# Will this change to a Trainium2 kernel pass its check?

The kernel runs 3 model parts in a row (gemma, jetmoe, whisper) on the 8 cores of one Trainium2 chip. It is written with Tile and Bass and kept as a source tree under src/, which a build step joins into one file. The check builds it, runs it in the instruction-level simulator with the race detector on, and compares the outputs with a reference. The source before the change passes.

## The change

~~~diff
--- a/src/common/plan.py
+++ b/src/common/plan.py
@@ -12,10 +12,10 @@
 _GEMMA = _stack(
     0,
     {
-        "hid0": 18432,
-        "hid1": 18432,
-        "hid2": 18432,
-        "hid3": 18432,
+        "x": 18432,
+        "xT": 18432,
+        "qkv": 18432,
+        "mixT": 18432,
         "wo": 9216,
         "h2": 18432,
         "wr": 9216,
@@ -28,6 +28,9 @@
     },
 )
 _ALL = {"const": (_end(_GEMMA, "gates"), 1568)}
+_GEMMA["hid"] = (_GEMMA["x"][0], 9216)
+_GEMMA["parts"] = (_end(_GEMMA, "hid"), 9216)
+_GEMMA["landed"] = _GEMMA["h2"]
 _GEMMA["w1_down"] = (_GEMMA["w1"][0], 8064)
 _GEMMA["rows"] = (_GEMMA["w2"][0], 18432)
 _GEMMA["mine"] = (_end(_GEMMA, "rows"), 4736)
@@ -35,14 +38,14 @@
     spans = [(_GEMMA[name][0] + offset + 8192 * i, 8192) for name, offset, count in places for i in range(count)]
     return {f"slot{i}": span for i, span in enumerate(spans)}
 _JETMOE = {
-    **_slots(("w1", 8064, 2), ("wr", 0, 1), ("hid0", 0, 2), ("hid1", 0, 2), ("hid2", 0, 2), ("hid3", 0, 2)),
+    **_slots(("xT", 0, 6), ("w1", 8064, 2), ("wr", 0, 1), ("x", 0, 2)),
     "shared": (_GEMMA["work"][0], 16896),
     "early": (_GEMMA["work"][0] + 16896, 5504),
     "gates": _GEMMA["gates"],
-    "route": (_GEMMA["h2"][0], 4512),
-    "hidden": (_GEMMA["h2"][0], 3200),
+    "route": (_GEMMA["mixT"][0] + 12288, 4512),
+    "hidden": (_GEMMA["mixT"][0] + 12288, 3200),
     "zeros": (_GEMMA["wr"][0] + 8192, 1024),
-    "hs_all": (_GEMMA["hid3"][0] + 16384, 11264),
+    "hs_all": (_GEMMA["mixT"][0] + 16384, 11264),
     "arrive": (_GEMMA["h2"][0], 8192),
     "near": (_GEMMA["h2"][0] + 8192, 10240),
     "xT": (_GEMMA["w0"][0], 16384),
@@ -52,7 +55,7 @@
     "temp": (_GEMMA["mine"][0], 3584),
     "keep": _GEMMA["keep"],
     "send": (_GEMMA["work"][0], 8192),
-    "dense_a": (_GEMMA["hid3"][0] + 16384, 11264),
+    "dense_a": (_GEMMA["mixT"][0] + 16384, 11264),
     "dense_b": (_GEMMA["rows"][0], 11264),
     "dense_w": (_GEMMA["h2"][0], 18432),
 }
@@ -65,13 +68,13 @@
     "load3": _on("shared", 8192, 8704),
     "keep": _on("keep", 0, 4288),
     "temp": _on("temp", 0, 3584),
-    "w_mid": _on("slot5", 0, 18432),
-    "w_up": _on("slot7", 0, 18432),
-    "w_down": _on("slot3", 0, 18432),
+    "w_mid": _on("slot0", 0, 18432),
+    "w_up": _on("slot0", 18432, 18432),
+    "w_down": _on("slot0", 36864, 16384),
     "memT": _on("slot9", 0, 16384),
     "kv": _on("routed", 0, 16384),
-    "land": _on("slot0", 0, 16384),
-    "small": _on("slot2", 0, 8192),
+    "land": _on("slot6", 0, 16384),
+    "small": _on("slot8", 0, 8192),
     "residual": _on("early", 0, 5504),
     "late1": _on("rows", 0, 12288),
     "residual2": _on("rows", 12288, 3968),
@@ -104,13 +107,14 @@
         "w_gate_section": (0, 2, 4),
         "w_up_section": (1, 3, 5),
         "y2": (6, 7),
+        "y2_sum": (1, 3, 1, 0),
     },
     "jetmoe": {
         "route": 5,
         "weigh": 4,
         "all": tuple(range(N_BANKS)),
         "x_turned": (6, 0),
-        "shared": (0, 0, 6, 0),
+        "shared": (6, 0, 6, 0),
         "shared_turned": (6, 7),
         "shared_rows": (6, 7),
         "gathered": (1, 2, 3, 4, 5, 7),
--- a/src/gemma/config.py
+++ b/src/gemma/config.py
@@ -7,6 +7,8 @@
 COLS = D // N_CORES
 FF = 9216
 FC = FF // N_CORES
+THIRD = D // 3
+CHUNK = D // 6
 NG = 3
 EPS = 1e-6
 ROOT_D = 1.0 / 48.0
@@ -24,7 +26,7 @@
         "g_m": (EIGHT,),
         "w_gate": (None, EIGHT),
         "w_up": (None, EIGHT),
-        "w_down": (None, EIGHT),
+        "w_down": (EIGHT, None),
         "g_m2": (EIGHT,),
     }
 
--- a/src/gemma/down.py
+++ b/src/gemma/down.py
@@ -1,19 +1,28 @@
 from src.common.exchange import slots
 from src.common.handover import store_on_root
-from src.common.matmul import accumulate, scaled_sum
+from src.common.matmul import accumulate, copy, scaled_sum
 from src.common.norms import square_sum
-from src.common.types import ALU, P, SP
-from src.gemma.config import COLS, D, NG, ROOT_D
+from src.common.types import ACT, ALU, DVE, P, SP
+from src.gemma.config import CHUNK, COLS, D, N_CORES, NG, ROOT_D, THIRD
 from src.gemma.oproj import scale
-ORDER = [(r, g, j) for some in (range(6), (6, 7)) for g in range(NG) for r in some for j in range(3)]
+UNITS = [(g, j) for g in range(NG) for j in range(3)]
 def down(k, t):
-    nc, y = k.nc, k.map.bank("y2", [P, COLS], turn=t)
-    pairs = [(k.hid[t, g][:, r, j, :], k.w_down[9 * r + 3 * g + j]) for r, g, j in ORDER]
-    half = len(pairs) // 2
-    k.half_product = accumulate(nc, y[:], pairs[:half], last=False)
-    yield
-    k.last_product = accumulate(nc, y[:], pairs[half:], first=False)
-    yield
+    nc, part = k.nc, k.parts[t % 2]
+    if t > 1:
+        k.ex_out.release(part)
+    for c in range(D // CHUNK):
+        ps = k.map.bank("y2", [P, CHUNK], turn=c)
+        third, at = divmod(CHUNK * c, THIRD)
+        w = k.w_down[len(UNITS) * third : len(UNITS) * (third + 1)]
+        accumulate(nc, ps[:], [(k.hid[t, g][:, j, :], w[n][:, at : at + CHUNK]) for n, (g, j) in enumerate(UNITS)])
+        copy(nc, (DVE, ACT)[c % 2], part[:, CHUNK * c : CHUNK * c + CHUNK], ps[:])
+        if c == D // CHUNK - 1:
+            shares = part[:].rearrange("p (s c) -> p s c", s=N_CORES)
+            k.ex_out.everyone(k.landed[t][:], shares, rearrange="R p S c -> S p R c").wait()
+        yield
+def sum_shares(k, t):
+    nc, y = k.nc, k.map.bank("y2_sum", [P, COLS], turn=t)
+    accumulate(nc, y[:], [(k.const.ident[:], k.landed[t][:, r, :]) for r in range(N_CORES)])
     square_sum(nc, y[:], k.mine[t][:, 2:3], k.junk[:], ROOT_D)
     nc.vector.tensor_tensor(out=k.y2[t % 2][:], in0=y[:], in1=k.g_m2[:], op=ALU.mult)
 def output_columns(k, t):
--- a/src/gemma/loads.py
+++ b/src/gemma/loads.py
@@ -1,7 +1,7 @@
 import concourse.bass as bass
 from src.common.stream import Load, as_row, by_partition, by_tile, in_steps, whole
 from src.common.types import N_CORES, P
-from src.gemma.config import COLS, D
+from src.gemma.config import COLS, D, FC, THIRD
 def load_gain(k):
     k.stream.aside(k.nc.scalar, [(k.ga_raw[:], by_partition(k.ins["g_a"]))])
 def load_columns(k):
@@ -40,19 +40,19 @@
     src = src.rearrange("R (p j) c -> p R j c", j=2)
     cuts = [(slice(r, r + step), j) for r in range(0, N_CORES, step) for j in range(2)]
     return Load([w], [(dst[:, rs, j, :], src[:, rs, j, :]) for rs, j in cuts])
-def load_gate_up(k, g, after):
+def load_gate_up(k, g, step, after=None, window=()):
     k.map.free(f"w{g}")
     for name in ("w_gate", "w_up"):
         k.w_all[name, g] = k.map.tile(f"w{g}", f"{name}{g}", [P, 16, 384])
-    k.stream.section(f"gemma_gate_up{g}", [main_rows(k, name, g, 8) for name in ("w_gate", "w_up")], after=after)
+    loads = [main_rows(k, name, g, step) for name in ("w_gate", "w_up")]
+    k.stream.section(f"gemma_gate_up{g}", loads, after, window)
 def load_down(k, region, count, old=None):
     k.map.free(old or region)
-    rows = k.ins["w_down"].rearrange("(n i p) c -> n p i c", p=P, i=2)
+    rows = k.ins["w_down"].rearrange("(n p) c -> n p c", p=P)
     loads = []
     for _ in range(count):
-        n = len(k.w_down) // 2
-        w = k.map.tile(region, f"w_down{n}", [P, 2, COLS])
-        k.w_down += [w[:, 0, :], w[:, 1, :]]
-        loads.append(whole(w, rows[n]))
+        third, n = divmod(len(k.w_down), FC // P)
+        k.w_down.append(k.map.tile(region, f"w_down{third}_{n}", [P, THIRD]))
+        loads.append(whole(k.w_down[-1], rows[n, :, THIRD * third : THIRD * (third + 1)]))
     k.stream.section(f"gemma_down{len(k.w_down)}", loads)
 
--- a/src/gemma/mlp.py
+++ b/src/gemma/mlp.py
@@ -1,4 +1,3 @@
-from src.common.exchange import slots
 from src.common.matmul import accumulate
 from src.common.steps import critical, gated
 from src.common.types import AF, P
@@ -19,13 +18,13 @@
         accumulate(nc, ps[name][:, j, :], hidden_pairs(k, name, g, t, j))
         if m % 2:
             yield
-    r2, h = spread_scale(k, t), k.hid_mine[n % len(k.hid_mine)]
+    r2, h = spread_scale(k, t), k.hid[t, g]
     scratch = k.gate[:], k.gelu[i][:], k.up[i][:]
     gated(nc, AF.Gelu_apprx_tanh, h[:], ps["w_gate"][:], ps["w_up"][:], r2, scratch)
 def gate_up_pipeline(k, g, t, n):
     nc, i, (pe, dve, act) = k.nc, n % 2, k.sems.steps()
     ps = {name: k.map.bank(name + "_section", [P, 3, P], turn=n) for name in NAMES}
-    gelu, up, h = k.gelu[i], k.up[i], k.hid_mine[n % len(k.hid_mine)]
+    gelu, up, h = k.gelu[i], k.up[i], k.hid[t, g]
     read = [*(k.w_all[name, g] for name in NAMES), *k.w_rest.values(), k.h_main[t], k.h_rest[t]]
     done = {
         (pe, 2): read,
@@ -42,7 +41,4 @@
             last.then_inc(pe, 1)
         scratch = k.gate[:], gelu[:], up[:]
         gated(nc, AF.Gelu_apprx_tanh, h[:], ps["w_gate"][:], ps["w_up"][:], r2, scratch, (pe, dve, act))
-def send_hidden(k, g, t, n):
-    src = k.hid_mine[n % len(k.hid_mine)]
-    k.ex_hid.everyone(k.hid[t, g][:], src[:], **slots(2)).wait()
 
--- a/src/gemma/order_attention.py
+++ b/src/gemma/order_attention.py
@@ -98,7 +98,7 @@
     residual(k, 1)
     run(o3)
     mlp_input(k, 1)
-    load_gate_up(k, 1, k.last_x1T)
+    load_gate_up(k, 1, 2, k.last_x1T, [(3, 3)])
 def attention_half(k):
     for part in (begin, project, attention, output):
         part(k)
--- a/src/gemma/order_mlp.py
+++ b/src/gemma/order_mlp.py
@@ -1,13 +1,12 @@
 from src.common.order import run
 from src.gemma.config import NT
-from src.gemma.down import down, output_columns
+from src.gemma.down import down, output_columns, sum_shares
 from src.gemma.loads import load_down, load_gate_up
-from src.gemma.mlp import gate_up, gate_up_pipeline, send_hidden
+from src.gemma.mlp import gate_up, gate_up_pipeline
 from src.gemma.oproj import mlp_input, mlp_scale, residual, share
-from src.gemma.plan import place_hidden
+from src.gemma.plan import place_hidden, place_output
 def first_units(k):
-    k.hid = {}
-    place_hidden(k, range(3))
+    place_hidden(k)
     s0, s1, s2, s3 = (mlp_scale(k, t) for t in range(NT))
     u0, u1, u2, u3 = (gate_up(k, 0, t, t) for t in range(NT))
     share(k, 3, "y")
@@ -32,57 +31,45 @@
     run(u1)
     run(u2, 3)
     run(s2, 1)
-    place_hidden(k, (3,))
-    k.ex.settle()
-    k.ex_hid = k.net.open(k.hid.values(), sends=12, lanes=5)
-    load_gate_up(k, 2, None)
-    load_down(k, "wo", 8)
-    send_hidden(k, 0, 0, 0)
-    send_hidden(k, 0, 1, 1)
+    load_gate_up(k, 2, 8)
+    load_down(k, "wo", 6)
     run(u3, 1)
     run(s2)
     run(u2)
-    send_hidden(k, 0, 2, 2)
     run(u3, 1)
     run(s3, 1)
     run(u3, 1)
     run(s3)
     run(u3)
-    send_hidden(k, 0, 3, 3)
-def other_units(k, g):
+def other_units(k, g, beside=None):
     if g == 1:
-        load_down(k, "w0", 21)
+        load_down(k, "w0", 16)
+    if beside:
+        beside()
     for t in range(NT):
-        n = NT * g + t
-        if n >= len(k.hid_mine):
-            k.ex_hid.release(k.hid_mine[n % len(k.hid_mine)])
-        gate_up_pipeline(k, g, t, n)
-        send_hidden(k, g, t, n)
+        gate_up_pipeline(k, g, t, NT * g + t)
     if g == 1:
-        load_down(k, "w1_down", 7, "w1")
-def down_tile(k, t, between=None):
+        load_down(k, "w1_down", 5, "w1")
+def begin_down(k):
+    k.ex.settle()
+    place_output(k)
+def down_tile(k, t):
     steps = down(k, t)
+    run(steps, 2)
+    if t > 1:
+        output_columns(k, t - 2)
+    run(steps, 1)
+    if t:
+        sum_shares(k, t - 1)
     run(steps, 1)
     if t:
         share(k, t - 1, "z")
-    if t == 3:
-        output_columns(k, 1)
-    if between:
-        between()
-    run(steps, 1)
-    if t == 2:
-        output_columns(k, 0)
     run(steps)
-    if t == 0:
-        k.ex_hid.settle()
-        k.ex.settle()
-        k.map.free("work")
-    k.map.free(f"hid{t}")
     if t == NT - 1:
-        k.map.free("wo", "w0", "w1_down")
+        k.map.free("hid", "wo", "w0", "w1_down")
 def last_share(k):
     share(k, NT - 1, "z")
 def end(k):
     k.ex_out.settle()
-    k.map.free("keep", "mine")
+    k.map.free("keep", "mine", "parts", "landed")
 
--- a/src/gemma/plan.py
+++ b/src/gemma/plan.py
@@ -5,10 +5,10 @@
     m: Space = k.map
     k.ga_raw = m.tile("work", "ga_raw", [P, KD])
     k.rot_raw = m.tile("w1", "rot_raw", [P, 2, NT, P])
-    k.x = [m.tile("hid0", f"x{t}", [P, D]) for t in range(NT)]
-    k.wq = m.tile("hid2", "wq", [P, KD, HD])
-    k.wk = m.tile("hid2", "wk", [P, KD, P])
-    k.wv = m.tile("hid2", "wv", [P, KD, P])
+    k.x = [m.tile("x", f"x{t}", [P, D]) for t in range(NT)]
+    k.wq = m.tile("qkv", "wq", [P, KD, HD])
+    k.wk = m.tile("qkv", "wk", [P, KD, P])
+    k.wv = m.tile("qkv", "wv", [P, KD, P])
     k.wo = m.tile("wo", "wo", [P, 16, COLS])
     k.xs = m.tile("work", "xs", [P, NT, COLS])
     k.g2_raw = m.tile("w1", "g2_raw", [1, 2, COLS])
@@ -20,8 +20,8 @@
         k.w_all[name, 0] = m.tile("w0", f"{name}0", [P, 16, 384])
 def place_attention(k):
     m = k.map
-    k.xT = [m.tile("hid1", f"xT{u}", [P, KD, 256]) for u in range(2)]
-    k.mixT = [m.tile("hid3", f"mixT{t}", [P, N_CORES, 2, P]) for t in range(NT)]
+    k.xT = [m.tile("xT", f"xT{u}", [P, KD, 256]) for u in range(2)]
+    k.mixT = [m.tile("mixT", f"mixT{t}", [P, N_CORES, 2, P]) for t in range(NT)]
     k.cs = m.tile("w1", "cs", [P, 3, T])
     k.rot = m.tile("w1", "rot", [P, 2, NT, P])
     k.k_mine = [m.tile("w2", f"k_mine{u}", [P, 256]) for u in range(2)]
@@ -58,19 +58,19 @@
     k.gate = m.tile("work", "gate", [P, 3, P], F32)
     k.gelu = [m.tile("work", f"gelu{i}", [P, 3, P]) for i in range(2)]
     k.up = [m.tile("work", f"up{i}", [P, 3, P]) for i in range(2)]
-    k.hid_mine = [m.tile("work", f"hid_mine{i}", [P, 3, P]) for i in range(5)]
 def open_early(k):
     landing = [*k.k_raw, *k.v, *k.mixT, *k.rows.values(), *k.h_main, *k.h_rest]
     k.ex = k.net.open(landing, sends=24, lanes=6)
-def place_hidden(k, tiles):
-    for t in tiles:
-        k.map.free(f"hid{t}")
-        k.hid.update({(t, g): k.map.tile(f"hid{t}", f"hid{t}{g}", [P, N_CORES, 3, P]) for g in range(NG)})
+def place_hidden(k):
+    k.map.free("x", "xT", "qkv", "mixT")
+    k.hid = {(t, g): k.map.tile("hid", f"hid{t}{g}", [P, 3, P]) for t in range(NT) for g in range(NG)}
 def place_output(k):
     m = k.map
-    m.free("h2", "w2", "wr")
+    m.free("h2", "w2", "wr", "work")
+    k.parts = [m.tile("parts", f"part{i}", [P, D]) for i in range(2)]
+    k.landed = [m.tile("landed", f"landed{t}", [P, N_CORES, COLS]) for t in range(NT)]
     k.y2 = [m.tile("mine", f"y2_{i}", [P, COLS], F32) for i in range(2)]
     k.row["z"], k.rows["z"] = (m.tile("mine", name, [P, P], F32) for name in ("row_z", "rows_z"))
     k.out_all = [m.tile("rows", f"out{t}", [P, N_CORES, COLS]) for t in range(NT)]
-    k.ex_out = k.net.open([k.rows["z"], *k.out_all], sends=8, lanes=8)
+    k.ex_out = k.net.open([k.rows["z"], *k.out_all, *k.landed], sends=12, lanes=8)
 
--- a/src/jetmoe/config.py
+++ b/src/jetmoe/config.py
@@ -27,7 +27,7 @@
 N_PIECES = ND * F // PIECE
 BLOCKS_PER_PIECE = PIECE // P
 RING = 11
-EARLY = 5
+EARLY = 9
 BLOCKS_BEFORE = 11
 GROUPS = ((0, 6), (6, 4), (10, 3), (13, 3))
 N_GROUPS = len(GROUPS)
--- a/src/schedule.py
+++ b/src/schedule.py
@@ -2,9 +2,8 @@
 from src.common.order import Warm, look_back
 from src.gemma.config import NT
 from src.gemma.order_attention import attention_half
-from src.gemma.down import output_columns, store as store_gemma
-from src.gemma.plan import place_output
-from src.gemma.order_mlp import down_tile, end as end_gemma, first_units, last_share, other_units
+from src.gemma.down import output_columns, store as store_gemma, sum_shares
+from src.gemma.order_mlp import begin_down, down_tile, end as end_gemma, first_units, last_share, other_units
 from src.jetmoe.combine import store, sum_batch
 from src.jetmoe.config import D as D_JETMOE, EARLY, LAST, OWN, RING, TB, batch_columns
 from src.jetmoe.loads import load_gates, load_ring, weight_pieces
@@ -22,48 +21,49 @@
     self_attention, spread_vectors,
 )
 from src.whisper.plan import open_exchange, place_first, place_late, place_middle, place_small, place_x
-def early_pieces(j, end, after=None):
+def early_pieces(j, end):
     first = len(j.ring.slots)
     add_slots(j, end)
-    load_ring(j, first, end, window=2, after=after)
+    load_ring(j, first, end, window=2)
 def gemma(g, j):
     attention_half(g)
     place_gates(j)
     load_gates(j)
     first_units(g)
-    other_units(g, 1)
-    other_units(g, 2)
-def gemma_to_jetmoe(g, j):
-    place_output(g)
-    j.x = in_place(g.out_all, D_JETMOE)
     j.pieces = weight_pieces(j.ins)
     place_ring(j)
-    down_tile(g, 0)
-    early_pieces(j, 3, g.half_product)
+    other_units(g, 1, lambda: early_pieces(j, 6))
+    other_units(g, 2, lambda: early_pieces(j, 8))
+def gemma_to_jetmoe(g, j):
+    begin_down(g)
+    j.x = in_place(g.out_all, D_JETMOE)
     first_part(j)
     early_pieces(j, EARLY)
+    down_tile(g, 0)
+    second_part(j)
     down_tile(g, 1)
-    second_part(j)
+    third_part(j)
     down_tile(g, 2)
-    third_part(j)
-    down_tile(g, 3, lambda: fourth_part(j))
+    fourth_part(j)
+    down_tile(g, 3)
     begin_start(j)
     load_slots_in_use(j)
-    last_share(g)
     turn_half(j, 0, 0)
     gather(j, 0)
+    turn_half(j, 0, 1)
     output_columns(g, 2)
-    turn_half(j, 0, 1)
+    turn_half(j, 1, 0)
+    sum_shares(g, 3)
     gather(j, 1)
-    turn_half(j, 1, 0)
+    last_share(g)
+    turn_half(j, 1, 1)
+    shared_tile(j, 0)
+    gather(j, 2)
     output_columns(g, 3)
     load_flag(j)
     place_last_bank(j)
-    turn_half(j, 1, 1)
-    shared_tile(j, 0)
-    gather(j, 2)
+    shared_tile(j, 1)
     turn_half(j, 2, 0)
-    shared_tile(j, 1)
     turn_half(j, 2, 1)
     end_gemma(g)
 def jetmoe(g, j, w):
~~~

## Review

The diff replaces the gemma hidden-state exchange by partial down products that are exchanged afterwards, and it moves many regions in src/common/plan.py. Nothing has been read yet. Which regions, offsets and bank tables does src/common/plan.py hold before the change?

~~~text
$ cat -n src/common/plan.py | sed -n '1,80p'
1	SBUF_BYTES = 212_832
2	BANK_BYTES = 2048
3	N_BANKS = 8
4	def _stack(base, sizes):
5	    spans = {}
6	    for name, size in sizes.items():
7	        spans[name] = (base, size)
8	        base += size
9	    return spans
10	def _end(spans, name):
11	    return sum(spans[name])
12	_GEMMA = _stack(
13	    0,
14	    {
15	        "hid0": 18432,
16	        "hid1": 18432,
17	        "hid2": 18432,
18	        "hid3": 18432,
19	        "wo": 9216,
20	        "h2": 18432,
21	        "wr": 9216,
22	        "w0": 24576,
23	        "w1": 24576,
24	        "w2": 24576,
25	        "work": 22400,
26	        "keep": 4288,
27	        "gates": 256,
28	    },
29	)
30	_ALL = {"const": (_end(_GEMMA, "gates"), 1568)}
31	_GEMMA["w1_down"] = (_GEMMA["w1"][0], 8064)
32	_GEMMA["rows"] = (_GEMMA["w2"][0], 18432)
33	_GEMMA["mine"] = (_end(_GEMMA, "rows"), 4736)
34	def _slots(*places):
35	    spans = [(_GEMMA[name][0] + offset + 8192 * i, 8192) for name, offset, count in places for i in range(count)]
36	    return {f"slot{i}": span for i, span in enumerate(spans)}
37	_JETMOE = {
38	    **_slots(("w1", 8064, 2), ("wr", 0, 1), ("hid0", 0, 2), ("hid1", 0, 2), ("hid2", 0, 2), ("hid3", 0, 2)),
39	    "shared": (_GEMMA["work"][0], 16896),
40	    "early": (_GEMMA["work"][0] + 16896, 5504),
41	    "gates": _GEMMA["gates"],
42	    "route": (_GEMMA["h2"][0], 4512),
43	    "hidden": (_GEMMA["h2"][0], 3200),
44	    "zeros": (_GEMMA["wr"][0] + 8192, 1024),
45	    "hs_all": (_GEMMA["hid3"][0] + 16384, 11264),
46	    "arrive": (_GEMMA["h2"][0], 8192),
47	    "near": (_GEMMA["h2"][0] + 8192, 10240),
48	    "xT": (_GEMMA["w0"][0], 16384),
49	    "routed": (_GEMMA["w0"][0], 16384),
50	    "rows": (_GEMMA["w0"][0] + 16384, 16256),
51	    "sg": (_GEMMA["rows"][0], 14784),
52	    "temp": (_GEMMA["mine"][0], 3584),
53	    "keep": _GEMMA["keep"],
54	    "send": (_GEMMA["work"][0], 8192),
55	    "dense_a": (_GEMMA["hid3"][0] + 16384, 11264),
56	    "dense_b": (_GEMMA["rows"][0], 11264),
57	    "dense_w": (_GEMMA["h2"][0], 18432),
58	}
59	def _on(name, offset, size):
60	    return (_JETMOE[name][0] + offset, size)
61	_WHISPER = {
62	    "x": (_end(_JETMOE, "temp"), 2560),
63	    "load1": _on("sg", 0, 18432),
64	    "load2": _on("hs_all", 0, 11264),
65	    "load3": _on("shared", 8192, 8704),
66	    "keep": _on("keep", 0, 4288),
67	    "temp": _on("temp", 0, 3584),
68	    "w_mid": _on("slot5", 0, 18432),
69	    "w_up": _on("slot7", 0, 18432),
70	    "w_down": _on("slot3", 0, 18432),
71	    "memT": _on("slot9", 0, 16384),
72	    "kv": _on("routed", 0, 16384),
73	    "land": _on("slot0", 0, 16384),
74	    "small": _on("slot2", 0, 8192),
75	    "residual": _on("early", 0, 5504),
76	    "late1": _on("rows", 0, 12288),
77	    "residual2": _on("rows", 12288, 3968),
78	    "late2": _on("arrive", 0, 8192),
79	}
80	PLAN = {"all": _ALL, "gemma": _GEMMA, "jetmoe": _JETMOE, "whisper": _WHISPER}
~~~

With the printed sizes, h2 starts at 82944, wr at 101376, w0 at 110592, w1 at 135168 and w2 at 159744. After the change the jetmoe region route covers 67584 to 72096 and hs_all starts at 71680, so these overlap. The listing of regions gave the offsets of all three model parts, but neither the guard for a reused region nor the list of source files has been printed. Which files exist, and which of them define free, tile and bank of the memory map?

~~~text
$ grep -rnE 'def |^class ' src/common
src/common/handover.py:3:def in_place(tiles, width):
src/common/handover.py:5:def to_everyone(block, landing, cols, rows):
src/common/handover.py:7:def store_on_root(k, by_engine):
src/common/registers.py:2:def load_values(k, src, engines, low, high, reason):
src/common/registers.py:7:class CoreIndex:
src/common/registers.py:8:    def __init__(self, nc):
src/common/registers.py:10:    def on(self, queue):
src/common/registers.py:14:def by_core(k, engine, queue, values):
src/common/arena.py:5:def bytes_of(shape, dtype):
src/common/arena.py:10:class Arena:
src/common/arena.py:11:    def __init__(self, sbuf, psum):
src/common/arena.py:16:    def claim(self, layer, region):
src/common/arena.py:25:    def tile(self, layer, region, name, shape, dtype):
src/common/arena.py:33:    def bank(self, layer, bank, shape, dtype, name):
src/common/arena.py:37:class Space:
src/common/arena.py:38:    def __init__(self, arena, layer):
src/common/arena.py:40:    def tile(self, region, name, shape, dtype=BF16):
src/common/arena.py:42:    def tiles(self, region, specs):
src/common/arena.py:44:    def free(self, *regions):
src/common/arena.py:47:    def banks(self, what):
src/common/arena.py:49:    def bank(self, what, shape, dtype=F32, turn=0):
src/common/spread.py:3:def spread_row(k, out, row):
src/common/spread.py:5:def gather_columns(k, out, rows):
src/common/spread.py:8:def split(nc, hi, lo, value):
src/common/spread.py:11:def diagonal(k, out, column):
src/common/spread.py:13:def sum_rows(k, out, values):
src/common/spread.py:15:def feature_columns(k, rows, cols, ps):
src/common/spread.py:20:class SplitSpread:
src/common/spread.py:21:    def __init__(self, k, diag, out, bank):
src/common/spread.py:24:    def hi(self, c, col, engine=DVE):
src/common/spread.py:26:    def lo(self, c, col):
src/common/spread.py:31:    def multiply(self, c):
src/common/spread.py:35:    def out(self, c):
src/common/stream.py:7:class Load:
src/common/stream.py:10:def by_partition(ap):
src/common/stream.py:13:def by_tile(ap):
src/common/stream.py:16:def as_row(ap):
src/common/stream.py:18:def in_steps(tile, src, step):
src/common/stream.py:20:def whole(tile, src):
src/common/stream.py:22:class Stream:
(153 lines in all)
~~~

src/common/arena.py defines Arena and Space. Hazards to examine are reused regions, bank neighbours, landing buffers written early by other cores, and queue order. Do claim, free and bank add waits when memory passes to a new owner?

~~~text
$ cat -n src/common/arena.py | sed -n '1,65p'
1	from src.common.plan import BANKS, BANK_BYTES, N_BANKS, PLAN, SBUF_BYTES
2	from src.common.types import BF16, F32, I32
3	_BYTES = {BF16: 2, F32: 4, I32: 4}
4	_ALIGN = 32
5	def bytes_of(shape, dtype):
6	    size = _BYTES[dtype]
7	    for n in shape[1:]:
8	        size *= n
9	    return -(-size // _ALIGN) * _ALIGN
10	class Arena:
11	    def __init__(self, sbuf, psum):
12	        self.sbuf, self.psum = sbuf, psum
13	        self.claims = {}
14	        self.names = set()
15	        self.bank_tiles = 0
16	    def claim(self, layer, region):
17	        key = layer, region
18	        if key not in self.claims:
19	            start, size = PLAN[layer][region]
20	            assert start % _ALIGN == 0 and start + size <= SBUF_BYTES, key
21	            for other, (lo, hi, _) in self.claims.items():
22	                assert start + size <= lo or hi <= start, f"{key} lies on {other}, which is not free"
23	            self.claims[key] = [start, start + size, 0]
24	        return self.claims[key]
25	    def tile(self, layer, region, name, shape, dtype):
26	        claim, size = self.claim(layer, region), bytes_of(shape, dtype)
27	        start, end, used = claim
28	        assert start + used + size <= end, f"{layer} {region}: no room for {name}, {used} + {size} of {end - start}"
29	        assert (layer, name) not in self.names, f"two tiles of {layer} are named {name}"
30	        self.names.add((layer, name))
31	        claim[2] += size
32	        return self.sbuf.tile(list(shape), dtype, name=f"{layer}_{name}", offset=start + used)
33	    def bank(self, layer, bank, shape, dtype, name):
34	        assert 0 <= bank and bank + -(-bytes_of(shape, dtype) // BANK_BYTES) <= N_BANKS
35	        self.bank_tiles += 1
36	        return self.psum.tile(list(shape), dtype, name=f"{layer}_{name}_{self.bank_tiles}", offset=bank * BANK_BYTES)
37	class Space:
38	    def __init__(self, arena, layer):
39	        self.arena, self.layer = arena, layer
40	    def tile(self, region, name, shape, dtype=BF16):
41	        return self.arena.tile(self.layer, region, name, shape, dtype)
42	    def tiles(self, region, specs):
43	        return {name: self.tile(region, name, *spec) for name, *spec in specs}
44	    def free(self, *regions):
45	        for region in regions:
46	            del self.arena.claims[self.layer, region]
47	    def banks(self, what):
48	        return BANKS[self.layer][what]
49	    def bank(self, what, shape, dtype=F32, turn=0):
50	        bank = BANKS[self.layer].get(what, what)
51	        bank = bank[turn % len(bank)] if isinstance(bank, tuple) else bank
52	        return self.arena.bank(self.layer, bank, shape, dtype, what)
~~~

src/common/arena.py asserts that claimed regions do not overlap and creates each tile at its offset; it adds no wait of its own. The exchange code decides who may write a landing tile on another core. How does src/common/exchange.py give slots, counts, release and settle?

~~~text
$ cat -n src/common/exchange.py | sed -n '32,111p'
32	class Block:
33	    def __init__(self, net, stream, outs, sends, lanes, ledger, first):
34	        self.net, self.nc, self.ledger = net, net.nc, ledger
35	        n = RING if first else sends + lanes
36	        self.block = net.tc.collective(
37	            replica_groups=ALL, shared_outs=[as_ap(o) for o in outs], sems=n, stream=stream
38	        )
39	        self.cc = self.block.__enter__()
40	        slots = list(self.cc.sems)[n - sends - lanes :]
41	        self.arrivals, self.lanes = slots[:sends], slots[sends:]
42	        self.unread = []
43	        self.unread_by_root = []
44	    @property
45	    def last_send(self):
46	        return self.cc.last_trigger
47	    def _sent(self):
48	        if self.block is not None:
49	            self.block.__exit__(None, None, None)
50	            self.block = None
51	    def _lane(self):
52	        if self.ledger:
53	            return self.lanes[0]
54	        lane = self.lanes.pop(0)
55	        self.lanes.append(lane)
56	        while any(u[0] is lane for u in self.unread):
57	            self._settle_oldest()
58	        return lane
59	    def everyone(self, dst, src, tracked=False, **pattern):
60	        slot, how = self.arrivals.pop(0), {}
61	        if not tracked:
62	            lane = how["local_sem"] = self._lane()
63	            self.unread.append((lane, self.nc.gpsimd.remote_dma_broadcast_local_sem_inc, [src]))
64	        count = self.cc.remote_dma_broadcast_einops(dst, src, remote_sem=slot, **how, **pattern)
65	        self._sent()
66	        return Arrival(self, slot, count, [dst])
67	    def both(self, piece):
68	        return self.swap(lambda parity: [(flip, [piece(parity)]) for flip in (1, 0)])
69	    def swap(self, moves):
70	        slot, lane, topology = self.arrivals.pop(0), self._lane(), self.net.topology
71	        for arm, rank in topology.arms(POOL):
72	            chosen, transfers = moves(rank % 2), []
73	            for n, (flip, pieces) in enumerate(chosen):
74	                peer = topology.peer(arm, rank ^ flip).pa
75	                to = [([src], [bass.Dst(dst, rid=peer.rid, pnc=peer.pnc, write_sem=slot.sem)]) for dst, src in pieces]
76	                mask = topology.share(arm, rank ^ flip, n, len(chosen))
77	                copy = dict(pieces=to, alu_op=bass.HOSTGEN_ALU_COPY)
78	                transfers.append(bass.RemoteDMATransfer(dma_engine_mask=mask, **copy))
79	            self.cc.remote_dma_fused(transfers, local_sem=lane)
80	        every = [piece for parity in range(2) for _, pieces in moves(parity) for piece in pieces]
81	        self._sent()
82	        self.unread.append((lane, EVERY_PAIR, [src for _, src in every]))
83	        return Arrival(self, slot, EVERY_PAIR, [dst for dst, _ in every])
84	    def root(self, place, src, landing, tracked=False):
85	        slot, lane, topology = self.arrivals.pop(0), None if tracked else self._lane(), self.net.topology
86	        self.unread_by_root += [] if tracked else [(lane, src)]
87	        for arm, rank in topology.arms(POOL):
88	            if not rank:
89	                self.cc.wait_inc(slot, topology.root_increments, acquire=landing)
90	                continue
91	            root, mask = topology.peer(arm, 0).pa, topology.engines(arm, 0)
92	            how = {} if tracked else {"local_sem": lane}
93	            self.cc.remote_dma(
94	                place(rank), src, remote_sem=slot, pid=root.pnc, routing_id=root.rid, dma_engine_mask=mask, **how
95	            )
96	        self._sent()
97	    def settle_root(self):
98	        for arm, rank in self.net.topology.arms(POOL):
99	            if rank:
100	                count = self.net.topology.engines(arm, 0).bit_count()
101	                for sent_on, source in self.unread_by_root:
102	                    self.cc.wait_inc(sent_on, count, acquire_for_writing=[source])
103	    def _settle_oldest(self):
104	        lane, count, sources = self.unread.pop(0)
105	        self.cc.wait_inc(lane, count, acquire_for_writing=sources, block_collective=True)
106	    def release(self, tile):
107	        name = tile[:].tensor.name
108	        while any(src.tensor.name == name for u in self.unread for src in u[2]):
109	            self._settle_oldest()
110	    def settle(self):
111	        if self.ledger:
~~~

Block in src/common/exchange.py takes sends plus lanes as semaphores (RING for the first block opened), and the change opens ex_out with sends of 12 and lanes of 8. The hid, parts, slot and route regions must be claimed and freed without overlap. The schedule diff moves ring loads ahead of the gemma units of sections 1 and 2, after first_units, and reorders shares and gathers. What is the exact order of parts in src/schedule.py before the change, with the parts after jetmoe and whisper?

~~~text
$ cat -n src/schedule.py | sed -n '1,80p'
1	from src.common.handover import in_place, to_everyone
2	from src.common.order import Warm, look_back
3	from src.gemma.config import NT
4	from src.gemma.order_attention import attention_half
5	from src.gemma.down import output_columns, store as store_gemma
6	from src.gemma.plan import place_output
7	from src.gemma.order_mlp import down_tile, end as end_gemma, first_units, last_share, other_units
8	from src.jetmoe.combine import store, sum_batch
9	from src.jetmoe.config import D as D_JETMOE, EARLY, LAST, OWN, RING, TB, batch_columns
10	from src.jetmoe.loads import load_gates, load_ring, weight_pieces
11	from src.jetmoe.order import (
12	    begin_start, collect_first, end, fall_back, first_part, fourth_part, gate_projection, gather, last_rows, last_sums,
13	    last_tiles, rows, second_part, settle, shared_tile, third_part, turn_half, up_projection,
14	)
15	from src.jetmoe.overflow import load_flag
16	from src.jetmoe.plan import add_slots, place_gates, place_last_bank, place_ring
17	from src.jetmoe.route import load_slots_in_use
18	from src.whisper.config import D as D_WHISPER
19	from src.whisper.loads import load_first, load_second
20	from src.whisper.order import (
21	    background, before_x, first_norm, first_residual, mix, mlp_half as whisper_mlp, queries, scores, second_residual,
22	    self_attention, spread_vectors,
23	)
24	from src.whisper.plan import open_exchange, place_first, place_late, place_middle, place_small, place_x
25	def early_pieces(j, end, after=None):
26	    first = len(j.ring.slots)
27	    add_slots(j, end)
28	    load_ring(j, first, end, window=2, after=after)
29	def gemma(g, j):
30	    attention_half(g)
31	    place_gates(j)
32	    load_gates(j)
33	    first_units(g)
34	    other_units(g, 1)
35	    other_units(g, 2)
36	def gemma_to_jetmoe(g, j):
37	    place_output(g)
38	    j.x = in_place(g.out_all, D_JETMOE)
39	    j.pieces = weight_pieces(j.ins)
40	    place_ring(j)
41	    down_tile(g, 0)
42	    early_pieces(j, 3, g.half_product)
43	    first_part(j)
44	    early_pieces(j, EARLY)
45	    down_tile(g, 1)
46	    second_part(j)
47	    down_tile(g, 2)
48	    third_part(j)
49	    down_tile(g, 3, lambda: fourth_part(j))
50	    begin_start(j)
51	    load_slots_in_use(j)
52	    last_share(g)
53	    turn_half(j, 0, 0)
54	    gather(j, 0)
55	    output_columns(g, 2)
56	    turn_half(j, 0, 1)
57	    gather(j, 1)
58	    turn_half(j, 1, 0)
59	    output_columns(g, 3)
60	    load_flag(j)
61	    place_last_bank(j)
62	    turn_half(j, 1, 1)
63	    shared_tile(j, 0)
64	    gather(j, 2)
65	    turn_half(j, 2, 0)
66	    shared_tile(j, 1)
67	    turn_half(j, 2, 1)
68	    end_gemma(g)
69	def jetmoe(g, j, w):
70	    store_gemma(g, range(NT - 1))
71	    look_back(g.nc, [g.out_all[NT - 1]])
72	    add_slots(j, RING)
73	    load_ring(j, EARLY, RING)
74	    store_gemma(g, [NT - 1])
75	    last_tiles(j)
76	    g.map.free("rows")
77	    j.map.free("hidden")
78	    fall_back(j)
79	    j.map.free("keep", "temp")
80	    place_x(w)
~~~

The order file of jetmoe holds begin_start and first_part to fourth_part. The new route region overlaps hs_all by 416 bytes, 71680 to 72096. What do first_part to begin_start claim and free?

~~~text
$ cat -n src/jetmoe/order.py | sed -n '1,80p'
1	from src.common.order import Warm, make_zeros
2	from src.common.types import ACT, AF, DVE, PE, POOL, SP
3	from src.jetmoe.combine import (
4	    collect, owned_mask, owned_positions, owned_products, send_rows, sum_batch, weigh_rows, weigh_turn,
5	)
6	from src.jetmoe.config import BLOCKS_BEFORE, LAST, ND, RING, TB
7	from src.jetmoe.dispatch import (
8	    evacuate_gathered, evacuate_tile, gather_tile, norm_scale, slot_scales, slot_scales_prepare, sum_squares,
9	    transpose_tile,
10	)
11	from src.jetmoe.down import down_section, last_rows_section
12	from src.jetmoe.loads import keep_own_rows, load_own_gates, load_shared
13	from src.jetmoe.overflow import dense, overflow_counts, overflow_flag, overflow_limits, overflow_product
14	from src.jetmoe.plan import open_exchange, place_early, place_experts, place_routed, place_send, place_start
15	from src.jetmoe.route import (
16	    count_routed, load_window_starts, make_tables, number_slots, owner_totals, pick_mine,
17	    window_product, window_starts,
18	)
19	from src.jetmoe.routed import Pipeline, gate_section, up_section
20	from src.jetmoe.shared import shared_activate, shared_gather, shared_products, shared_rows_exchange, shared_turn
21	FETCHING = (PE, DVE, ACT, POOL, SP)
22	def first_part(k):
23	    place_early(k)
24	    load_shared(k)
25	    load_own_gates(k)
26	    k.nc.scalar.preload_act_table(AF.Silu)
27	    k.warm = Warm(k, make_zeros(k, "zeros"), lambda bank: k.bank[bank])
28	    make_tables(k)
29	    overflow_limits(k)
30	    count_routed(k)
31	def second_part(k):
32	    number_slots(k)
33	    pick_mine(k)
34	    owner_totals(k)
35	    owned_mask(k)
36	def third_part(k):
37	    owned_products(k)
38	    first, held = window_product(k), overflow_product(k)
39	    window_starts(k, first)
40	    overflow_counts(k, held)
41	    owned_positions(k)
42	    weigh_rows(k)
43	def fourth_part(k):
44	    overflow_flag(k)
45	    weigh_turn(k)
46	    load_window_starts(k)
47	def begin_start(k):
48	    k.map.free("route")
49	    place_start(k)
50	    k.squares, k.hs = [], []
51	def turn_half(k, b, h):
52	    transpose_tile(k, b, h)
53	    evacuate_tile(k, b, h)
54	def gather(k, b):
55	    sum_squares(k, b)
56	    gather_tile(k, b)
57	def shared_tile(k, b, scaled=False):
58	    shared_products(k, b)
59	    if not scaled:
60	        norm_scale(k, b)
61	    k.hs.append(shared_activate(k, b))
62	def last_tiles(k):
63	    last = TB - 1
64	    k.tc.mark_branch_hint_location("dense", "LikelyTaken", engines=FETCHING)
65	    norm_scale(k, last - 1)
66	    gather(k, last)
67	    for h in range(2):
68	        turn_half(k, last, h)
69	    norm_scale(k, last)
70	    slot_scales_prepare(k, 0, last)
71	    slot_scales_prepare(k, last, TB)
72	    shared_tile(k, last - 1, scaled=True)
73	    slot_scales(k)
74	    evacuate_gathered(k, (ND - 1, *range(0, 4)))
75	    shared_products(k, last)
76	    evacuate_gathered(k, range(4, BLOCKS_BEFORE))
77	    for b in range(last):
78	        shared_turn(k, b, k.hs[b])
79	    keep_own_rows(k)
80	def fall_back(k):
~~~

src/jetmoe/plan.py holds place_ring, add_slots and place_last_bank. Which regions do its tiles claim, and when does hs_all, zeros, early, xT, rows and sg become live?

~~~text
$ cat -n src/jetmoe/plan.py | sed -n '1,80p'
1	from src.common.arena import Space
2	from src.common.ring import Ring
3	from src.common.types import F32, I32, N_CORES, P
4	from src.jetmoe.config import (
5	    BATCHES, CAP, D, DSL, E, FSJ, FSL, IN_SBUF, ND, NF, N_BANKS, OWN, PIECE, RING, T, TB, batch_width,
6	)
7	def place_gates(k):
8	    k.gates = k.map.tile("gates", "gates", [P, TB, E])
9	    k.gT16 = k.map.tile("gates", "gT16", [P, ND])
10	def place_early(k):
11	    m: Space = k.map
12	    k.ws = m.tile("shared", "ws", [P, 2, ND, FSL])
13	    k.wsd = m.tile("shared", "wsd", [P, FSJ, DSL])
14	    k.gates_own = m.tile("early", "gates_own", [OWN, E])
15	    k.lower = m.tile("early", "lower", [P, P])
16	    k.iota1 = m.tile("early", "iota1", [P, CAP], F32)
17	    k.before = m.tile("early", "before", [P, E + 1])
18	    k.pair = m.tile("early", "pair", [P, OWN])
19	    k.is_mine = m.tile("early", "is_mine", [P, E], F32)
20	    k.total = m.tile("early", "total", [P, E])
21	    k.gT = m.tile("early", "gT", [P, ND], F32)
22	    k.pos1 = m.tile("early", "pos1", [P, TB, E], F32)
23	    k.pick = m.tile("early", "pick", [P, TB, CAP])
24	    k.starts = m.tile("early", "starts", [1, E + 1], I32)
25	    k.weigh = m.tile("early", "weigh", [P, 2, OWN])
26	    k.groups = m.tile("early", "groups", [P, N_CORES + 1])
27	    k.limit = m.tile("early", "limit", [N_CORES + 1, 1], F32)
28	    k.flag = m.tile("early", "flag", [1, 1], I32)
29	    k.ssq = m.tile("early", "ssq", [P, TB], F32)
30	    k.rstd = m.tile("early", "rstd", [P, TB], F32)
31	def place_ring(k):
32	    k.ring = Ring(k.sems, RING)
33	def add_slots(k, end):
34	    for n in range(len(k.ring.slots), end):
35	        k.ring.slots.append(k.map.tile(f"slot{n}", f"slot{n}", [P, PIECE]))
36	def place_start(k):
37	    m = k.map
38	    k.xT = m.tile("xT", "xT", [P, ND, T])
39	    k.sx = m.tile("rows", "sx", [P, D])
40	    k.hT = m.tile("rows", "hT", [P, ND, CAP])
41	    k.hsT = m.tile("rows", "hsT", [P, 2, T])
42	    k.s_send = m.tile("rows", "s_send", [P, TB, DSL])
43	    k.slot_rstd = m.tile("rows", "slot_rstd", [P, CAP], F32)
44	    k.hs_last = m.tile("rows", "hs_last", [P, FSL])
45	    k.sg_last = m.tile("rows", "sg_last", [P, FSL], F32)
46	    k.bank = [None, *(m.bank("all", [P, 512], turn=i) for i in range(1, N_BANKS))]
47	def place_last_bank(k):
48	    k.bank[0] = k.map.bank("all", [P, 512])
49	def place_experts(k):
50	    m = k.map
51	    k.hs_all = m.tile("hs_all", "hs_all", [P, FSJ, T])
52	    k.y_recv = [m.tile("arrive", f"y_recv{i}", [P, 2, batch_width(i)]) for i in range(len(BATCHES))]
53	    k.near, k.far = [], []
54	    for i, in_sbuf in enumerate(IN_SBUF):
55	        n, rows = batch_width(i), T - in_sbuf * OWN
56	        k.near.append(m.tile("near", f"near{i}", [P, in_sbuf // 2, n]))
57	        k.far.append([k.nc.dram_tensor(f"far{i}", [rows, n], k.near[i].dtype)] if rows else [])
58	    k.sg = m.tile("sg", "sg", [P, NF, CAP], F32)
59	def place_routed(k):
60	    k.map.free("xT")
61	    k.hid = k.map.tile("routed", "hid", [P, NF, CAP])
62	    k.yw = k.map.tile("routed", "yw", [P, ND, 2, N_CORES, 16])
63	def place_send(k):
64	    k.map.free("shared")
65	    k.y_send = [k.map.tile("send", f"y_send{i}", [P, 2, batch_width(i)]) for i in range(len(BATCHES))]
66	def open_exchange(k, *hand_over):
67	    landing = [k.hs_all, k.sx[0:OWN, :], *k.y_recv, *k.near, *(far for fars in k.far for far in fars), *hand_over]
68	    k.ex = k.net.open(landing, sends=3 + 2 * len(BATCHES) + len(hand_over) * 2, lanes=7)
~~~

src/gemma/order_mlp.py settled k.ex before the w2 load; the change moves settle to begin_down. Hazard: a send source whose memory is reloaded before its lane is waited for. The gemma plan places tiles in w1, w2, h2, work and keep. Which tiles are placed in each region, and in which order, in src/gemma/plan.py?

~~~text
$ cat -n src/gemma/plan.py | sed -n '1,76p'
1	from src.common.arena import Space
2	from src.common.types import F32, N_CORES, P
3	from src.gemma.config import COLS, D, FC, HD, KD, NG, NT, T
4	def place_loads(k):
5	    m: Space = k.map
6	    k.ga_raw = m.tile("work", "ga_raw", [P, KD])
7	    k.rot_raw = m.tile("w1", "rot_raw", [P, 2, NT, P])
8	    k.x = [m.tile("hid0", f"x{t}", [P, D]) for t in range(NT)]
9	    k.wq = m.tile("hid2", "wq", [P, KD, HD])
10	    k.wk = m.tile("hid2", "wk", [P, KD, P])
11	    k.wv = m.tile("hid2", "wv", [P, KD, P])
12	    k.wo = m.tile("wo", "wo", [P, 16, COLS])
13	    k.xs = m.tile("work", "xs", [P, NT, COLS])
14	    k.g2_raw = m.tile("w1", "g2_raw", [1, 2, COLS])
15	    k.gm_raw = m.tile("work", "gm_raw", [P, 2])
16	    k.gr_raw = m.tile("work", "gr_raw", [16, 2])
17	    k.w_all, k.w_rest, k.w_down = {}, {}, []
18	    for name in ("w_gate", "w_up"):
19	        k.w_rest[name] = m.tile("wr", f"{name}_rest", [P, 2, FC])
20	        k.w_all[name, 0] = m.tile("w0", f"{name}0", [P, 16, 384])
21	def place_attention(k):
22	    m = k.map
23	    k.xT = [m.tile("hid1", f"xT{u}", [P, KD, 256]) for u in range(2)]
24	    k.mixT = [m.tile("hid3", f"mixT{t}", [P, N_CORES, 2, P]) for t in range(NT)]
25	    k.cs = m.tile("w1", "cs", [P, 3, T])
26	    k.rot = m.tile("w1", "rot", [P, 2, NT, P])
27	    k.k_mine = [m.tile("w2", f"k_mine{u}", [P, 256]) for u in range(2)]
28	    k.v_mine = [m.tile("w2", f"v_mine{u}", [P, 2, P]) for u in range(2)]
29	    k.k_raw = [m.tile("w1", f"k_raw{u}", [P, 2, 256]) for u in range(2)]
30	    k.kT = [m.tile("w1", f"kT{u}", [P, 2, 256]) for u in range(2)]
31	    k.v = [m.tile("w1", f"v{u}", [P, 2, 2, P]) for u in range(2)]
32	    k.tmp_k = [m.tile("w1", f"tmp_k{i}", [P, 2, 256]) for i in range(2)]
33	    k.tmp_q = [m.tile("w1", f"tmp_q{i}", [P, 2, P]) for i in range(2)]
34	    k.q_raw = [m.tile("w1", f"q_raw{i}", [P, 2, P]) for i in range(2)]
35	    k.qT = [m.tile("w2", f"qT{t}", [P, 2, P]) for t in range(NT)]
36	    k.mix = [m.tile("w2", f"mix{t}", [P, 2, P]) for t in range(NT)]
37	    k.att = [
38	        m.tiles("w2", [(f"th{i}", [P, 384], F32), (f"p{i}", [P, 384]), (f"pT{i}", [P, 384])])
39	        | m.tiles("work", [(f"st{i}", [P, 8], F32)])
40	        for i in range(2)
41	    ]
42	    k.yg = [m.tile("w2", f"yg{t}", [P, COLS], F32) for t in range(NT)]
43	    k.junk = m.tile("keep", "junk", [P, COLS])
44	    k.junk_x = m.tile("w2", "junk_x", [P, D])
45	    k.sx, k.sx_eps, k.ra = (m.tile("work", name, [P, NT], F32) for name in ("sx", "sx_eps", "ra"))
46	def place_mlp(k):
47	    m = k.map
48	    k.h_main = [m.tile("h2", f"h_main{t}", [P, 16, P]) for t in range(NT)]
49	    k.h_rest = [m.tile("h2", f"h_rest{t}", [P, 2, P]) for t in range(NT)]
50	    k.row = {n: m.tile("work", f"row_{n}", [P, P], F32) for n in "yx"}
51	    k.rows = {n: m.tile("work", f"rows_{n}", [P, P], F32) for n in "yx"}
52	    k.mine = [m.tile("keep", f"mine{t}", [P, 8], F32) for t in range(NT)]
53	    k.r = [m.tile("keep", f"roots{t}", [P, 8], F32) for t in range(NT)]
54	    k.x1 = m.tile("keep", "x1_mine", [P, NT, COLS])
55	    k.x1T = [(m.tile("work", f"x1T{t}", [P, 2, P]), m.tile("work", f"x1r{t}", [16, 2, P])) for t in range(NT)]
56	    k.r2 = m.tile("work", "r2", [P, NT, P], F32)
57	    k.diag = m.tile("work", "diag", [P, P], F32)
58	    k.gate = m.tile("work", "gate", [P, 3, P], F32)
59	    k.gelu = [m.tile("work", f"gelu{i}", [P, 3, P]) for i in range(2)]
60	    k.up = [m.tile("work", f"up{i}", [P, 3, P]) for i in range(2)]
61	    k.hid_mine = [m.tile("work", f"hid_mine{i}", [P, 3, P]) for i in range(5)]
62	def open_early(k):
63	    landing = [*k.k_raw, *k.v, *k.mixT, *k.rows.values(), *k.h_main, *k.h_rest]
64	    k.ex = k.net.open(landing, sends=24, lanes=6)
65	def place_hidden(k, tiles):
66	    for t in tiles:
67	        k.map.free(f"hid{t}")
68	        k.hid.update({(t, g): k.map.tile(f"hid{t}", f"hid{t}{g}", [P, N_CORES, 3, P]) for g in range(NG)})
69	def place_output(k):
70	    m = k.map
71	    m.free("h2", "w2", "wr")
72	    k.y2 = [m.tile("mine", f"y2_{i}", [P, COLS], F32) for i in range(2)]
73	    k.row["z"], k.rows["z"] = (m.tile("mine", name, [P, P], F32) for name in ("row_z", "rows_z"))
74	    k.out_all = [m.tile("rows", f"out{t}", [P, N_CORES, COLS]) for t in range(NT)]
75	    k.ex_out = k.net.open([k.rows["z"], *k.out_all], sends=8, lanes=8)
~~~

src/gemma/plan.py opens k.ex with 24 sends and 6 lanes, and a block without a ledger settles the unread sends of a lane before it gives that lane out again. The use of k.ex in other gemma files is needed to count the sends ahead of the w2 load and the sources that remain unread. Which lines call everyone, swap, both, root, release or settle over the whole of src?

~~~text
$ grep -rnE '\.(everyone|swap|both|root|release|settle|settle_root)\(' src
src/jetmoe/shared.py:39:        k.ex.everyone(
src/jetmoe/shared.py:61:    k.ex.everyone(sx, k.s_send[:], tracked=True, rearrange="R (S i) b f -> S (i b) R f").wait()
src/jetmoe/order.py:113:    k.ex.settle()
src/jetmoe/order.py:114:    k.ex.settle_root()
src/jetmoe/combine.py:31:    return k.ex.everyone(k.y_recv[i][:], k.y_send[i][:], tracked=i == 0, **dealt(2))
src/jetmoe/combine.py:65:    k.ex.root(place, near[0:OWN, 0, :], landing)
src/whisper/cross_attn.py:105:    k.ex.everyone(k.CO[:], k.cmixO[:], **slots(1)).wait()
src/whisper/cross_attn.py:106:    k.ex.everyone(k.CM[:], k.cmixC[:], **slots(1)).wait()
src/whisper/cross_attn.py:111:    k.ex.both(half).wait()
src/whisper/cross_kv.py:84:    k.ex.swap(moves).wait()
src/whisper/cross_kv.py:92:    k.ex.swap(moves).wait()
src/whisper/mlp.py:87:    k.ex.everyone(k.Y3[:], src, **dealt(1)).wait()
src/whisper/mlp.py:95:    k.ex.root(lambda rank: k.OUT[:, rank, :], k.yc[:], [k.OUT[:]], tracked=True)
src/whisper/order.py:95:    bg.settle()
src/whisper/order.py:101:    k.bg.settle()
src/whisper/order.py:105:    k.bg.settle()
src/whisper/order.py:140:    k.ex.settle()
src/whisper/columns.py:46:    k.ex.everyone(
src/whisper/self_attn.py:54:    k.ex.everyone(k.MO[:], k.mixO[:], **slots(1)).wait()
src/whisper/self_attn.py:56:    k.ex.everyone(k.MC[:], k.mixC[:], repeat="R (s q) t -> S (R s) q t", sizes=dict(s=16, q=2)).wait()
src/whisper/self_attn.py:61:    k.ex.swap(moves).wait()
src/gemma/order_mlp.py:36:    k.ex.settle()
src/gemma/order_mlp.py:58:            k.ex_hid.release(k.hid_mine[n % len(k.hid_mine)])
src/gemma/order_mlp.py:77:        k.ex_hid.settle()
src/gemma/order_mlp.py:78:        k.ex.settle()
src/gemma/order_mlp.py:86:    k.ex_out.settle()
src/gemma/down.py:22:    k.ex_out.everyone(k.out_all[t][:], own, **slots(1)).wait()
src/gemma/mlp.py:47:    k.ex_hid.everyone(k.hid[t, g][:], src[:], **slots(2)).wait()
src/gemma/attention.py:43:    k.ex.everyone(k.mixT[t][:], k.mix[t][:], **slots(2)).wait()
src/gemma/qkv.py:34:    k.ex.both(lambda parity: (k.k_raw[u][:, parity, :], k.k_mine[u][:])).wait()
src/gemma/qkv.py:43:    k.ex.both(lambda parity: (k.v[u][:, parity, :, :], k.v_mine[u][:])).wait()
src/gemma/oproj.py:34:    k.ex.everyone(landing, a[:], **slots(2)).wait()
src/gemma/oproj.py:36:    k.ex.everyone(k.h_rest[t][:], b[:], **stacked(2)).wait()
src/common/handover.py:6:    block.everyone(landing[:, cols], rows, **stacked(1)).wait()
src/common/order.py:41:            self.settle()
src/common/exchange.py:68:        return self.swap(lambda parity: [(flip, [piece(parity)]) for flip in (1, 0)])
src/common/norms.py:19:    block.everyone(landing, row, **stacked(1)).wait()
src/common/norms.py:40:    block.everyone(landing[:], st[:], **slots(1)).wait()
~~~

The order of sends, of the four residual steps and of the settle in the gemma MLP is decided by the order files. What does src/gemma/order_mlp.py run before and after its line 36, and where do shares y and x of every tile stand?

~~~text
$ cat -n src/gemma/order_mlp.py | sed -n '1,80p'
1	from src.common.order import run
2	from src.gemma.config import NT
3	from src.gemma.down import down, output_columns
4	from src.gemma.loads import load_down, load_gate_up
5	from src.gemma.mlp import gate_up, gate_up_pipeline, send_hidden
6	from src.gemma.oproj import mlp_input, mlp_scale, residual, share
7	from src.gemma.plan import place_hidden
8	def first_units(k):
9	    k.hid = {}
10	    place_hidden(k, range(3))
11	    s0, s1, s2, s3 = (mlp_scale(k, t) for t in range(NT))
12	    u0, u1, u2, u3 = (gate_up(k, 0, t, t) for t in range(NT))
13	    share(k, 3, "y")
14	    share(k, 1, "x")
15	    run(u0, 1)
16	    residual(k, 2)
17	    run(u0, 1)
18	    share(k, 2, "x")
19	    mlp_input(k, 2)
20	    run(s0, 1)
21	    run(u0, 1)
22	    residual(k, 3)
23	    run(s0)
24	    run(u0)
25	    run(u1, 1)
26	    share(k, 3, "x")
27	    mlp_input(k, 3)
28	    run(u1, 1)
29	    run(s1, 1)
30	    run(u1, 1)
31	    run(s1)
32	    run(u1)
33	    run(u2, 3)
34	    run(s2, 1)
35	    place_hidden(k, (3,))
36	    k.ex.settle()
37	    k.ex_hid = k.net.open(k.hid.values(), sends=12, lanes=5)
38	    load_gate_up(k, 2, None)
39	    load_down(k, "wo", 8)
40	    send_hidden(k, 0, 0, 0)
41	    send_hidden(k, 0, 1, 1)
42	    run(u3, 1)
43	    run(s2)
44	    run(u2)
45	    send_hidden(k, 0, 2, 2)
46	    run(u3, 1)
47	    run(s3, 1)
48	    run(u3, 1)
49	    run(s3)
50	    run(u3)
51	    send_hidden(k, 0, 3, 3)
52	def other_units(k, g):
53	    if g == 1:
54	        load_down(k, "w0", 21)
55	    for t in range(NT):
56	        n = NT * g + t
57	        if n >= len(k.hid_mine):
58	            k.ex_hid.release(k.hid_mine[n % len(k.hid_mine)])
59	        gate_up_pipeline(k, g, t, n)
60	        send_hidden(k, g, t, n)
61	    if g == 1:
62	        load_down(k, "w1_down", 7, "w1")
63	def down_tile(k, t, between=None):
64	    steps = down(k, t)
65	    run(steps, 1)
66	    if t:
67	        share(k, t - 1, "z")
68	    if t == 3:
69	        output_columns(k, 1)
70	    if between:
71	        between()
72	    run(steps, 1)
73	    if t == 2:
74	        output_columns(k, 0)
75	    run(steps)
76	    if t == 0:
77	        k.ex_hid.settle()
78	        k.ex.settle()
79	        k.map.free("work")
80	    k.map.free(f"hid{t}")
~~~

Of 24 k.ex sends with 6 lanes, mix is the eighth at latest and its lane is settled before the fourteenth; the late sources x1T and row_x lie in work, freed after the new settle. Bank 0 is None until place_last_bank. Which entries do turn_half and gather use?

~~~text
$ cat -n src/jetmoe/dispatch.py | sed -n '1,75p'
1	from src.common.matmul import accumulate, copy, evacuate_scaled, turn
2	from src.common.norms import rsqrt, square_sum
3	from src.common.order import ignore
4	from src.common.spread import split
5	from src.common.types import ACT, ALU, BF16, DVE, P, ts
6	from src.jetmoe.config import CAP, D, EPS, ND, PER_BANK, STRIDE, SUMS, TB
7	def sum_squares(k, b):
8	    junk = k.hT[:].rearrange("p j s -> p (j s)")[:, 0:D]
9	    k.squares.append(square_sum(k.nc, k.x[b], k.ssq[:, b : b + 1], junk))
10	def norm_scale(k, b):
11	    sums, one = k.ssq[:, b : b + 1], k.rstd[:, b : b + 1]
12	    k.nc.vector.tensor_scalar(sums, sums, 1.0 / D, EPS, ALU.mult, ALU.add)
13	    rsqrt(k, one, sums)
14	def x_blocks(k, b):
15	    return k.x[b].rearrange("p (q j) -> p j q", j=ND)
16	def half_bank(k, b, h):
17	    bank = k.bank[k.map.banks("x_turned")[(b, h) == (TB - 1, 1)]]
18	    return bank[:].bitcast(BF16).rearrange("p (j t) -> p j t", j=ND // 2)
19	def transpose_tile(k, b, h):
20	    xv = x_blocks(k, b)
21	    turn(k.nc, k.const.ident, [(half_bank(k, b, h)[:, j, :], xv[:, 8 * h + j, :]) for j in range(ND // 2)])
22	def evacuate_tile(k, b, h):
23	    js, engine = ts(h, ND // 2), ACT if (b, h) == (TB - 1, 1) else DVE
24	    evacuate_scaled(k.nc, engine, k.xT[:, js, ts(b, P)], half_bank(k, b, h), k.gT[:, js])
25	def gather_place(k, j):
26	    return SUMS.one([k.bank[b] for b in k.map.banks("gathered")], j)
27	def gather_tile(k, b):
28	    for j in range(ND):
29	        k.nc.tensor.matmul(
30	            gather_place(k, j), x_blocks(k, b)[:, j, :], k.pick[:, b, :],
31	            start=b == 0 and j % PER_BANK == 0, stop=b == TB - 1, skip_group_check=True,
32	        )
33	def slot_scales_prepare(k, first, end):
34	    nc, tile, b = k.nc, k.map.tile, slice(first, end)
35	    if first == 0:
36	        k.rs_parts = [tile("temp", name, [P, TB]) for name in ("rs_hi", "rs_lo")]
37	        k.rs_wide = tile("keep", "rs_wide", [P, 2, TB, P])
38	    split(nc, *(part[:, b] for part in k.rs_parts), k.rstd[:, b])
39	    for n, part in enumerate(k.rs_parts):
40	        wide = part[:, b].rearrange("p (b o) -> p b o", o=1).to_broadcast([P, end - first, P])
41	        copy(nc, DVE, k.rs_wide[:, n, b], wide)
42	def slot_scales(k):
43	    out = k.bank[k.map.banks("gathered")[-1]][:, 2 * STRIDE : 2 * STRIDE + CAP]
44	    accumulate(k.nc, out, [(k.rs_wide[:, n // TB, n % TB, :], k.pick[:, n % TB, :]) for n in range(2 * TB)])
45	    copy(k.nc, DVE, k.slot_rstd[:], out)
46	def evacuate_gathered(k, js, signal=None):
47	    for j in js:
48	        done = k.nc.vector.scalar_tensor_tensor(
49	            k.hT[:, j, :], gather_place(k, j), k.gT[:, j : j + 1], k.slot_rstd[:], ALU.mult, ALU.mult
50	        )
51	        if signal is not None:
52	            done.then_inc(signal, 1)
53	        else:
54	            ignore(k.tc, done, k.squares, "the slots' scales come from the squares already")
~~~

Half_bank uses entry 6 of x_turned except for the last tile's second half, so bank 0 is not needed early there. The shared banks rely on the index used by shared_products, which after the change runs for tile 0 before bank 0 is placed and for tile 1 after it. What does the bank choice of shared tiles look like?

~~~text
$ grep -rnE 'banks\("shared|k\.bank\[|def (copy|accumulate|turn|evacuate_scaled)\(|engine (is|==|in) |nc\.scalar|hidden"|map\.bank\("(route|weigh|cut|turned|sums|sum_|row_)' src
src/jetmoe/dispatch.py:17:    bank = k.bank[k.map.banks("x_turned")[(b, h) == (TB - 1, 1)]]
src/jetmoe/dispatch.py:26:    return SUMS.one([k.bank[b] for b in k.map.banks("gathered")], j)
src/jetmoe/dispatch.py:43:    out = k.bank[k.map.banks("gathered")[-1]][:, 2 * STRIDE : 2 * STRIDE + CAP]
src/jetmoe/down.py:16:        k, SUMS.one(k.bank[b:], slot), w, k.hid[:, fb, :],
src/jetmoe/down.py:47:    sums = SUMS.of_bank(k.bank[b], n)
src/jetmoe/down.py:51:        last = nc.vector.tensor_copy(dst, src) if name == "vector" else nc.scalar.copy(dst, src)
src/jetmoe/down.py:62:        tb = k.bank[b][:].bitcast(BF16)
src/jetmoe/down.py:69:    src, dst = k.bank[TURN_BANKS[g][u]][:].bitcast(BF16)[:, 0:width], k.y_send[i][:, u, at : at + width]
src/jetmoe/overflow.py:38:    return k.bank[k.map.banks("dense")[n]]
src/jetmoe/route.py:41:    k.route_ps = k.map.bank("route", [P, 512])
src/jetmoe/shared.py:6:    return k.bank[k.map.banks("shared")[b]]
src/jetmoe/shared.py:16:        return nc.scalar.activation(sg[:], bank[:, 0:FSL], AF.Silu, scale=rs)
src/jetmoe/shared.py:20:    sg = k.map.tile("hidden", f"sg{b}", [P, FSL], F32) if p is None else k.sg_last
src/jetmoe/shared.py:21:    hs = k.map.tile("hidden", f"hs{b}", [P, FSL], BF16) if p is None else k.hs_last
src/jetmoe/shared.py:23:    step(nc.scalar, [], activate, sem)
src/jetmoe/shared.py:27:    return k.bank[k.map.banks("shared_turned")[b % 2]][:].bitcast(BF16)[:, 0 : 2 * P]
src/jetmoe/shared.py:35:    step(nc.scalar, [(sem, 3)] if p else [], copies, sem)
src/jetmoe/shared.py:45:    banks = k.map.banks("shared_rows")
src/jetmoe/shared.py:46:    return k.bank[banks[b % len(banks)]][:, 0:DSL]
src/jetmoe/shared.py:58:        step(k.nc.scalar, [(p.summed, b + 1)], lambda: k.nc.scalar.copy(rows, place), p.sent)
src/jetmoe/order.py:26:    k.nc.scalar.preload_act_table(AF.Silu)
src/jetmoe/order.py:27:    k.warm = Warm(k, make_zeros(k, "zeros"), lambda bank: k.bank[bank])
src/jetmoe/plan.py:48:    k.bank[0] = k.map.bank("all", [P, 512])
src/jetmoe/routed.py:60:        src, dst = SUMS.of_bank(k.bank[b], fs.stop - fs.start), k.sg[:, fs, :]
src/jetmoe/routed.py:61:        step(k.nc.scalar, [(p.filled, b + 1)], lambda: k.nc.scalar.activation(dst, src, AF.Silu), p.gated)
src/jetmoe/routed.py:64:        src, dst, sg = SUMS.of_bank(k.bank[b], fs.stop - fs.start), k.hid[:, fs, :], k.sg[:, fs, :]
src/jetmoe/loads.py:13:    first = k.index.on(k.nc.scalar) * QOWN
src/jetmoe/loads.py:15:        k.nc.scalar, [(k.gates_own[b::TB, :], k.ins["gates"][bass.ds(first + P * b, QOWN), :]) for b in range(TB)]
src/jetmoe/combine.py:35:        yield slice(at + n * width, at + (n + 1) * width), k.bank[b][0:OWN, 0:width], name
src/whisper/mlp.py:27:        nc.scalar.activation(
src/whisper/mlp.py:79:            engine, queue, sem = (ACT, nc.scalar, by_act) if b == 1 else (DVE, nc.vector, by_dve)
src/whisper/order.py:22:    k.nc.scalar.preload_act_table_set("natural_log_exp_and_others")
src/whisper/order.py:113:    k.nc.scalar.preload_act_table_set("gelu_apprx_tanh_and_others")
src/schedule.py:77:    j.map.free("hidden")
src/gemma/order_attention.py:21:    k.index.on(k.nc.scalar)
src/gemma/attention.py:27:    nc.scalar.activation(out=th, in_=s[:], func=AF.Tanh, scale=SCORE)
src/gemma/loads.py:6:    k.stream.aside(k.nc.scalar, [(k.ga_raw[:], by_partition(k.ins["g_a"]))])
src/gemma/loads.py:8:    mine = bass.ds(k.index.on(k.nc.scalar) * COLS, COLS)
src/gemma/loads.py:9:    k.stream.aside(k.nc.scalar, [(k.xs[:], by_tile(k.ins["x"])[:, :, mine])])
src/gemma/qkv.py:7:    k.nc.scalar.activation(out=k.junk[:, 0:1], in_=k.const.ones32[:, 0:1], func=AF.Exp)
(58 lines in all)
~~~

The last lines gave that shared.py line 6 indexes by tile, so tile 0 takes bank 6. The send pattern's limits were not shown. The arithmetic of partial products in bf16 also stays unmeasured. Does the check of the changed kernel agree with passes?

## Verdict

1. Change: hidden activations stay local; each core forms partial rows, sends column shares and sums eight. Regions, banks, ring loads and settles move.
2. Sources: order_mlp.py line 36 settled k.ex before w2 was reloaded. Now six lanes (src/gemma/plan.py line 64) settle mix, the eighth send, before the fourteenth; the late x1T and row_x sources lie in work, freed after the new settle.
3. Memory: arena.py line 22 refuses overlapping claims. Six early slots end at 67584, where route begins; order.py line 48 frees route before hs_all is placed. Parts are settled before slots 9 and 10.
4. Exchange: landed joins the opened outs; 4 landed, 4 z and 4 output sends match 12. part is released at t above 1; the arrival acquires landed.
5. Banks: half_bank keeps bank 6 until the last half; shared tile 0 takes 6, tile 1 takes 0 after place_last_bank; the last sum uses 0 beforehand.
6. y2: output_columns(t-2) precedes the sum that overwrites its buffer. Rows n equal 3g+j, thirds and columns agree.
7. Open: the encoding of the share pattern, the semaphore slots of the shifted streams, and bf16 tolerance were not read; likely harmless. The last weighs most.

Forecast: passes.

## The check

~~~text
tile_stack_gemma_jetmoe_whisper_b.py: 50 modules, 3252 lines
Relative error of output 0 in the simulator: 7.934e-03
Relative error of output 1 in the simulator: 8.979e-03
Relative error of output 2 in the simulator: 1.013e-02
1 passed
~~~

## What the pass rests on

The check agreed with passes; errors are 7.934e-03, 8.979e-03 and 1.013e-02. The two part buffers are rewritten from tile 2 on, guarded by the release in down. Which lines of lib/concourse/tile.py say what a send with a local_sem leaves to the kernel, and what acquire_for_writing does?

~~~text
$ grep -rnE 'acquire_for_writing|local_sem' lib/concourse/tile.py
(library or docs, not printed)
~~~

The search in lib/concourse/tile.py is directed at the docstrings near lines 640 to 700. Does that text say whether a write to a source of an unfinished send is refused at the build or left unordered?

~~~text
$ cat -n lib/concourse/tile.py | sed -n '625,700p'
(library or docs, not printed)
~~~

The einops broadcast of a collective block is defined at lib/concourse/tile.py line 952. What does its docstring say of the source's readers when a local semaphore is given by the kernel?

~~~text
$ cat -n lib/concourse/tile.py | sed -n '950,1020p'
(library or docs, not printed)
~~~

The patch must be placed in the file as it now stands. How do the lines of down in src/gemma/down.py read after the change, and does the release line occur once there?

~~~text
$ cat -n src/gemma/down.py | sed -n '8,34p'
8	UNITS = [(g, j) for g in range(NG) for j in range(3)]
9	def down(k, t):
10	    nc, part = k.nc, k.parts[t % 2]
11	    if t > 1:
12	        k.ex_out.release(part)
13	    for c in range(D // CHUNK):
14	        ps = k.map.bank("y2", [P, CHUNK], turn=c)
15	        third, at = divmod(CHUNK * c, THIRD)
16	        w = k.w_down[len(UNITS) * third : len(UNITS) * (third + 1)]
17	        accumulate(nc, ps[:], [(k.hid[t, g][:, j, :], w[n][:, at : at + CHUNK]) for n, (g, j) in enumerate(UNITS)])
18	        copy(nc, (DVE, ACT)[c % 2], part[:, CHUNK * c : CHUNK * c + CHUNK], ps[:])
19	        if c == D // CHUNK - 1:
20	            shares = part[:].rearrange("p (s c) -> p s c", s=N_CORES)
21	            k.ex_out.everyone(k.landed[t][:], shares, rearrange="R p S c -> S p R c").wait()
22	        yield
23	def sum_shares(k, t):
24	    nc, y = k.nc, k.map.bank("y2_sum", [P, COLS], turn=t)
25	    accumulate(nc, y[:], [(k.const.ident[:], k.landed[t][:, r, :]) for r in range(N_CORES)])
26	    square_sum(nc, y[:], k.mine[t][:, 2:3], k.junk[:], ROOT_D)
27	    nc.vector.tensor_tensor(out=k.y2[t % 2][:], in0=y[:], in1=k.g_m2[:], op=ALU.mult)
28	def output_columns(k, t):
29	    own = k.x1[:, t, :]
30	    scaled_sum(k.nc, own, k.y2[t % 2][:], scale(k, t, "z"), own)
31	    k.ex_out.everyone(k.out_all[t][:], own, **slots(1)).wait()
32	def store(k, tiles):
33	    moves = []
34	    for t in tiles:
~~~

The class text of the collective in lib/concourse/tile.py, lines 632 to 646, leaves sources of sends with a local semaphore to the kernel's own wait, and down.py lines 11 and 12 hold that wait for the two parts. Does the race detector object when tile 2 rewrites part0 without it?

The release in down makes Pool wait for the lane of the share send of tile t-2 and acquires the part for writing. Tile tracks nothing about the completion of a send with a local semaphore, so a dependency on the send would give the DVE and ACT copies of tile 2 into part0 no more than the send's own waits. The first copies of tile 2 precede output_columns(0), whose z arrival could show that peers received the shares. Without the release the race detector should report a RaceCondition between a copy into part0 and the broadcast's read.

~~~diff
--- a/src/gemma/down.py
+++ b/src/gemma/down.py
@@ -8,8 +8,6 @@
 UNITS = [(g, j) for g in range(NG) for j in range(3)]
 def down(k, t):
     nc, part = k.nc, k.parts[t % 2]
-    if t > 1:
-        k.ex_out.release(part)
     for c in range(D // CHUNK):
         ps = k.map.bank("y2", [P, CHUNK], turn=c)
         third, at = divmod(CHUNK * c, THIRD)
~~~

The build succeeds and the run ends in a data race: a RaceCondition on gemma_part0, between the remote broadcast's read of the shares of tile 0 and a DVE or ACT copy of tile 2.

~~~text
tile_stack_gemma_jetmoe_whisper_b.py: 50 modules, 3250 lines
E   concourse.bass_interp.WorkerRaceCondition: Worker process crashed during simulation: 1 (exit code 1), 2 (exit code 1), 3 (exit code 1), 4 (exit code 1), 5 (exit code 1), 6 (exit code 1), 7 (exit code 1), 8 (exit code 1)
E   Worker 1 raised bass_rust.RaceCondition: Single-core race (core 0)
E   WRITE(gemma_part0_3485) without proper synchronization with prior op READ(gemma_part0_3485) that updates collective_12_88 to 32, but this WRITE only waited on collective_12_88 >= 16. The prior op reads the source of core 0's remote-DMA group 26: 8 of 8 directions arrived; core 0 semaphore 126: arrival value 14, this WRITE is ordered after 16; core 6 semaphore 126: arrival value 14, this WRITE is ordered after 0; core 4 semaphore 126: arrival value 14, this WRITE is ordered after 0; core 1 semaphore 126: arrival value 14, this WRITE is ordered after 0; core 2 semaphore 126: arrival value 14, this WRITE is ordered after 0; core 7 semaphore 126: arrival value 14, this WRITE is ordered after 0; core 5 semaphore 126: arrival value 14, this WRITE is ordered after 0; core 3 semaphore 126: arrival value 14, this WRITE is ordered after 0 (semaphore values counted in increments since the start of the program).
E   Prior Instruction I-3643 :  PL RemoteDMABroadcastHostgenTriggerAnt wait:S[monotonic_254]>=R[Pool_monotonic_254_cnt] out=[dt.bfloat16@gemma_landed0_3487_set:[[2304, 128], [1, 2304]]] in=[dt.bfloat16@gemma_part0_3485_set:[[2304, 128], [1, 2304]]] contiguous_bytes=576 remote_sem=126 remote_sem_name=collective_0_88 local_sem_update=SyncUpdate(sync_type='semaphore', id=138, ant_name='collective_12_88', update_mode='sem-add-imm', update_value=16, update_reg=None) src_stride_d=576 src_stride_i=262144 src_stride_j=0 dst_stride_s=576 dst_stride_i=262144 dst_stride_j=0 dim_i=128 dim_j=1 dst_shared=False cce=0 cce_dtype=0 replica_group_size=8 port_peer_only=False  layer=timed_kernel
E   Current Instruction I-3804 : ACT TensorCopy wait:S[PE_88]>=1058 out=[dt.bfloat16@gemma_part0_3485_set+384:[[2304, 128], [1, 384]]] in=[dt.float32@gemma_y2_107_3794_set:[[384, 128], [1, 384]]]  update:S[Activation_88]++1 layer=timed_kernel
E   Prior READ AP: PhysicalAccessPattern(ap=[[2304, 128], [1, 288]], offset=288, dtype=dt.bfloat16, dynamic_ap_info=None, memref='gemma_part0_3485', memsetref='gemma_part0_3485_set', shape_register=None, bass_ap=None)
E   Current WRITE AP: PhysicalAccessPattern(ap=[[2304, 128], [1, 384]], offset=384, dtype=dt.bfloat16, dynamic_ap_info=None, memref='gemma_part0_3485', memsetref='gemma_part0_3485_set', shape_register=None, bass_ap=None)
E   Shadow view of prior READ:1535
E   Shadow view of current WRITE:1447
E   Prior Instruction Traceback:
E     File "test_sim_stack_gemma_jetmoe_whisper_b.py", line 1161, in test_tile_stack_gemma_jetmoe_whisper_b
E       _rtest()
E     File "test_sim_stack_gemma_jetmoe_whisper_b.py", line 867, in test_tile_stack_gemma_jetmoe_whisper_b
E       _ret = tile_stack_gemma_jetmoe_whisper_b_kernel(tc, ins, outs)
E     File "src/main.py:17, in tile_stack_gemma_jetmoe_whisper_b_kernel
E       schedule__run_program(*layers)
E     File "src/schedule.py:124, in schedule__run_program
E       schedule__gemma_to_jetmoe(g, j)
E     File "src/schedule.py:42, in schedule__gemma_to_jetmoe
E       gemma_order_mlp__down_tile(g, 0)
E     File "src/gemma/order_mlp.py:67, in gemma_order_mlp__down_tile
E       common_order__run(steps)
E     File "src/common/order.py:6, in common_order__run
E       next(steps)
E     File "src/gemma/down.py:19, in gemma_down__down
E       k.ex_out.everyone(k.landed[t][:], shares, rearrange="R p S c -> S p R c").wait()
E     File "src/common/exchange.py:64, in everyone
E       count = self.cc.remote_dma_broadcast_einops(dst, src, remote_sem=slot, **how, **pattern)
E     File "concourse/tile.py", line 989, in remote_dma_broadcast_einops
E     File "concourse/bass.py", line 830, in remote_dma_broadcast_einops
E   Current Instruction Traceback:
E     File "test_sim_stack_gemma_jetmoe_whisper_b.py", line 1161, in test_tile_stack_gemma_jetmoe_whisper_b
E       _rtest()
E     File "test_sim_stack_gemma_jetmoe_whisper_b.py", line 867, in test_tile_stack_gemma_jetmoe_whisper_b
E       _ret = tile_stack_gemma_jetmoe_whisper_b_kernel(tc, ins, outs)
E     File "src/main.py:17, in tile_stack_gemma_jetmoe_whisper_b_kernel
E       schedule__run_program(*layers)
E     File "src/schedule.py:124, in schedule__run_program
...
E     File "src/common/matmul.py:14, in common_matmul__copy
E       return nc.vector.tensor_copy(out, in_) if engine == common_types__DVE else nc.scalar.copy(out=out, in_=in_)
E   caused by RuntimeError: in instruction I-3804: OpDebugInfo(OpDebugInfoData { op_name: None, tensorizer_id: None, filename: Some("tile_stack_gemma_jetmoe_whisper_b.py"), lineno: Some(649), bass_funcname: Some("common_matmul__copy"), kernel_name: Some("test_tile_stack_gemma_jetmoe_whisper_b:timed_kernel"), 
E   (The other workers' errors are in this exception's `raised`, and on stderr.)
1 failed
~~~

## Why

In src/gemma/down.py, down alternates two tiles, part0 and part1, and sends each as shares through k.ex_out. From tile 2 on, k.ex_out.release(part) settles the lane of the earlier send before the DVE and ACT copies rewrite the part. With it the changed kernel passed. With lines 11 and 12 removed, the kernel built and the run ended in a RaceCondition: on core 0, an ACT copy into gemma_part0 had only waited for collective_12_88 at 16, while the broadcast that reads the part raises it to 32. The runs isolate this release alone; the moved k.ex.settle, the regions, the banks and the ring loads were not tested separately.

Here the send buffers reused in turn, hid_mine before the change and the parts after it, held with a release ahead of each reuse, and part0 raced without it.

Read before the verdict: src/common/plan.py:1-80, src/common/arena.py:1-65, src/common/exchange.py:32-111, src/schedule.py:1-80, src/jetmoe/order.py:1-80, src/jetmoe/plan.py:1-80, src/gemma/plan.py:1-76, src/gemma/order_mlp.py:1-80, src/jetmoe/dispatch.py:1-75.
